# Will this change to a Trainium2 kernel pass its check?

The kernel runs 3 model parts in a row (starcoder3, gmlpb, pe) on the 8 cores of one Trainium2 chip. It is written with Tile and Bass and kept as a source tree under src/, which a build step joins into one file. The check builds it, runs it in the instruction-level simulator with the race detector on, and compares the outputs with a reference. The source before the change passes.

## The change

~~~diff
--- a/src/common/exchange.py
+++ b/src/common/exchange.py
@@ -42,22 +42,32 @@
     def scatter(self, name, out, in_, pattern, after=(), **sizes):
         return self._send(name, out, in_, after, sizes, rearrange=pattern)
     def to_root(self, name, out_of, in_, after=()):
+        return self._direct(name, lambda rank: [(0, out_of(rank), in_)], 16, ROOT_TOTAL, after)
+    def to_group(self, name, parts_of, after=()):
+        near = lambda rank: [(4 * (rank // 4) + r, out, in_) for out, in_ in parts_of(rank) for r in range(4)]
+        n = 16 * len(near(0))
+        return self._direct(name, near, n, n, after)
+    def _direct(self, name, sends_of, most, total, after):
         arrived = Count(self.tc, "x_" + name)
         i, lane = self._lane()
         self.pool.wait(*after)
-        engines = {}
+        local, arrivals = {}, [0] * 8
         for arm in self.pool.e.switch_core_id():
-            rank = arm.logical % 8
-            phys = logical_to_physical_core_id(arm.logical - rank, arm.node_id_4)
-            root, mask = CoreAddress.from_physical(phys), get_dma_mask_from_physical(arm.pa.phys, phys)
-            assert engines.setdefault(rank, mask) == mask
-            self.pool.e.remote_dma(out_of(rank), in_, arrived.sem, lane.sem, root.pnc, root.rid, mask)
-            n = 16 - mask.bit_count()
-            if n:
-                self.pool.e.nop().then_inc(lane.sem, n)
-            if rank:
-                self.pool.e.nop().then_inc(arrived.sem, ROOT_TOTAL)
-        assert sum(m.bit_count() for m in engines.values()) == ROOT_TOTAL
-        self.last[i] = self.read = lane.expect(16)
-        return arrived.expect(ROOT_TOTAL)
+            rank, base = arm.logical % 8, arm.logical - arm.logical % 8
+            engines = 0
+            for to, out, in_ in sends_of(rank):
+                phys = logical_to_physical_core_id(base + to, arm.node_id_4)
+                peer, mask = CoreAddress.from_physical(phys), get_dma_mask_from_physical(arm.pa.phys, phys)
+                self.pool.e.remote_dma(out, in_, arrived.sem, lane.sem, peer.pnc, peer.rid, mask)
+                engines += mask.bit_count()
+                if rank not in local:
+                    arrivals[to] += mask.bit_count()
+            local[rank] = engines
+            if engines < most:
+                self.pool.e.nop().then_inc(lane.sem, most - engines)
+            if total == ROOT_TOTAL and rank:
+                self.pool.e.nop().then_inc(arrived.sem, total)
+        assert all(a == total or not a for a in arrivals), arrivals
+        self.last[i] = self.read = lane.expect(most)
+        return arrived.expect(total)
 
--- a/src/common/rope.py
+++ b/src/common/rope.py
@@ -18,7 +18,7 @@
     done = pe.mark(last)
     wide.give(i, done)
     dve.wait(done)
-    mark = dve.mark(dve.e.tensor_copy(out, half(ps)[:, : tiles * 128]))
+    mark = dve.mark(dve.e.tensor_copy(out.rearrange("f (p t) -> f t p", t=tiles), half(ps)[:, : tiles * 128].rearrange("f (t p) -> f t p", t=tiles)))
     ring.give(b, mark)
     return mark
 def apply(s, rot, rot_ready, q, ready, cos, sin, tables, out, ring, temps):
--- a/src/gmlp/order.py
+++ b/src/gmlp/order.py
@@ -12,17 +12,17 @@
         enter.project(s, b, big)
         if b == 0:
             win0_over = (s.pe, s.pe.n)
-            pos.turn(s, 0, ring, s.act)
+        pos.turn(s, b, ring, s.act)
         enter.send_side(s, b)
         if b == 0:
-            plan.load_wout1(s, 0, s.m["sv"])
+            plan.load_win1(s, (2,), s.m["sv"])
         else:
-            eplan.load(s, ("w_o",), s.m["sv"])
+            eplan.load(s, ("w_q",), s.m["sv"])
         fill(s, 3)
         gate.mix(s, b, big)
         if b == 0:
-            pos.turn(s, 1, ring, s.act)
-            plan.load_wout1(s, 1, s.m["gate"])
+            plan.load_win1(s, (3,), s.m["gate"])
+            plan.load_rest1(s)
             down.pull(s, 0, 4, 1)
         fill(s, 1 if b == 0 else 2)
         out = (s.gX, s.y1)[b]
@@ -31,10 +31,11 @@
             down.own(s, 0, 4, 1)
             down.send_rows(s, 0)
             s.sp.wait(win0_over, (s.pe, s.pe.n))
-            eplan.load(s, ("w_k", "w_q", "w_v"), None)
+            eplan.load(s, ("w_k",), None)
         x = out
+    eplan.load(s, ("w_v",), s.m["gate"])
     gate.send(s, ready[0])
-    eplan.load(s, ("w_up", "w_down"), s.m["gate"])
+    eplan.load(s, ("w_o", "w_up", "w_down"), s.m["all1", 0])
     eplan.load_scales(s)
     s.m["block1_over"] = [(s.pe, s.pe.n), (s.dve, s.dve.n), (s.act, s.act.n)]
 
--- a/src/gmlp/plan.py
+++ b/src/gmlp/plan.py
@@ -36,13 +36,14 @@
     s.m["gsbs"] = []
     for b in (0, 1):
         s.m["gsbs"] += [st.load(s.gs[b], ins[N + f"g_s{b}"].partition_broadcast(128)), st.load(s.bs[b], ins[N + f"b_s{b}"].partition_broadcast(128))]
-    s.m["win", 1] = st.slices(s.win[1], rows(ins[N + "w_in1"]), 1)
-def load_wout1(s, part, after):
-    k = slice(6 * part, 6 * part + 6)
+    load_win1(s, (0, 1), None)
+def load_win1(s, ks, after):
     s.sp.wait(after)
-    s.m.setdefault(("wout", 1), []).append(s.stream.load(s.wout[1][:, k], rows(s.ins[N + "w_out1"])[:, k]))
-    if part == 0:
-        s.m["wpos", 1] = s.stream.load(s.wpos_raw, rows(s.ins[N + "w_pos1"]), s.m["pos_turned", 0])
-    else:
-        s.m["bin", 1] = _rows(s, s.rows_c, s.ins[N + "b_in1"])
+    w = rows(s.ins[N + "w_in1"])
+    for k in ks:
+        s.m.setdefault(("win", 1), []).append(s.stream.load(s.win[1][:, k : k + 1], w[:, k : k + 1]))
+def load_rest1(s):
+    s.m["bin", 1] = _rows(s, s.rows_c, s.ins[N + "b_in1"])
+    s.m["wpos", 1] = s.stream.load(s.wpos_raw, rows(s.ins[N + "w_pos1"]), s.m["pos_turned", 0])
+    s.m["wout", 1] = s.stream.slices(s.wout[1], rows(s.ins[N + "w_out1"]), 6)
 
--- a/src/main.py
+++ b/src/main.py
@@ -3,7 +3,7 @@
 _8 = ("core_a", "core_b", "hbm")
 def input_shard_spec():
     s, p = "starcoder3_", "pe_"
-    spec = {s + n: (None, _8) for n in ("w_q", "w_o", "w_up")}
+    spec = {s + n: (None, _8) for n in ("w_q", "w_k", "w_v", "w_o", "w_up")}
     spec |= {s + n: ("core_a",) for n in ("b_k", "b_v")}
     spec |= {s + n: (_8,) for n in ("b_q", "b_o", "g_m", "b_m", "b_up")}
     spec[s + "w_down"] = (_8, None)
--- a/src/pe/plan.py
+++ b/src/pe/plan.py
@@ -36,7 +36,7 @@
     s.esmall, s.eln = q.take("esmall", [128, 4, TILES], F32), q.take("eln", [128, TILES, 8], F32)
 def load_early(s, after):
     st, ins = s.stream, s.ins
-    s.m["etab"] = [st.load(r, ins[N + n].rearrange("(t p) w -> p t w", p=128), after) for n, r in zip(("cos", "sin"), s.eraw)]
+    s.m["etab"] = [st.load(r, ins[N + n].rearrange("(p t) w -> p t w", p=128), after) for n, r in zip(("cos", "sin"), s.eraw)]
     s.m["ebo"] = st.load(s.ebo, ins[N + "b_o"].unsqueeze(0))
     s.m["ebd"] = st.load(s.rows_c[96:97, :], ins[N + "b_down"].unsqueeze(0))
 def load(s, names, after):
--- a/src/schedule.py
+++ b/src/schedule.py
@@ -33,6 +33,7 @@
     vectors.place(s, g)
     s.cos, s.sin = g.take("cos", [128, 640]), g.take("sin", [128, 640])
     s.eps, s.bq_scaled = g.take("eps", [128, 1], F32), g.take("bq_scaled", [128, 3], F32)
+    s.ga, s.ba = g.take("ga", [128, 24]), g.take("ba", [128, 24])
     early = s.early = region(s, "A")
     s.wide = Ring([early.take(f"wide{i}", [128, 5, 128]) for i in range(2)])
     s.raw_tables = [early.take(n + "_raw", [128, 5, 64]) for n in ("cos", "sin")]
--- a/src/star/first.py
+++ b/src/star/first.py
@@ -7,37 +7,31 @@
     f, b, d = region(s, "F"), region(s, "B"), region(s, "D")
     s.x = Ring([f.take(f"xin{i}", [128, D]) for i in range(4)])
     s.wq = b.take("wq", [128, 24, 384])
-    s.wk, s.wv = s.early.take("wk", [128, 24, 256]), s.early.take("wv", [128, 24, 256])
+    s.wk, s.wv = s.early.take("wk", [128, 24, 32]), s.early.take("wv", [128, 24, 32])
     s.hT = (d.take("hTa", [128, 24, 384]), d.take("hTb", [128, 24, 256]))
     s.x80 = region(s, "D", 18432).take("x80", [80, D])
     s.ln_small = s.early.take("ln_small", [80, 48], F32)
     s.ln_all = s.early.take("ln_all", [128, TILES, 2], F32)
-    s.ga, s.ba = s.early.take("ga", [128, 24]), s.early.take("ba", [128, 24])
 def load_first(s):
-    x = s.ins[N + "x"]
-    count = Count(s.tc, "x80")
+    x, count = s.ins[N + "x"], Count(s.tc, "x80")
     for i in range(TILES):
         e, pid = ((s.sp, s.pid["sp"]), (s.act, s.pid["act"]))[i % 2]
         s.m["x80"] = count.add(e.e.dma_start(out=s.x80[16 * i : 16 * i + 16, :], in_=x[s.ds(pid * 16 + 128 * i, 16), :]), 16)
-    s.m["x"], s.m["wq"], s.m["wkv"] = {}, [], []
+    s.m["x"], s.m["wq"] = {}, []
     for t in range(3):
         _load_x(s, t)
+    by_partition = lambda n: s.ins[N + n].rearrange("(p k) n -> p k n", p=128)
+    s.m["wkv"] = [s.stream.load(t, by_partition(n)) for t, n in ((s.wk, "w_k"), (s.wv, "w_v"))]
 def load_rest(s):
     s.sp.wait(s.m["ln_all"])
-    _load_w(s, 0)
-    _load_w(s, 1)
-    for t in (3, 4):
-        _load_x(s, t)
-        _load_w(s, t - 1)
+    for g in range(4):
+        k = slice(6 * g, 6 * g + 6)
+        s.m["wq"] += [s.stream.load(s.wq[:, k], s.ins[N + "w_q"].rearrange("(p k) n -> p k n", p=128)[:, k])] * 6
+        if g in (1, 2):
+            _load_x(s, g + 2)
 def _load_x(s, t):
     i, slot, free = s.x.open()
     s.m["x"][t] = (i, slot, s.stream.load(slot, s.ins[N + "x"][t * 128 : (t + 1) * 128, :], free))
-def _load_w(s, g):
-    k = slice(6 * g, 6 * g + 6)
-    by_partition = lambda n: s.ins[N + n].rearrange("(p k) n -> p k n", p=128)[:, k]
-    marks = [s.stream.load(t[:, k], by_partition(n)) for t, n in ((s.wk, "w_k"), (s.wv, "w_v"))]
-    s.m["wkv"] += [marks] * 6
-    s.m["wq"] += [s.stream.load(s.wq[:, k], by_partition("w_q"))] * 6
 def stats(s):
     dve, act, sm = s.dve, s.act, s.ln_small
     dve.wait(s.m["x80"])
--- a/src/star/norm2.py
+++ b/src/star/norm2.py
@@ -4,7 +4,7 @@
 from src.common.kit import F32, ALU
 from src.common.plan import region
 from src.common.vectors import col
-from src.star.config import N, CHUNKS, TILES, D
+from src.star.config import N, TILES, D
 def place(s):
     t = region(s, "G", 2304, 2304 + 2560)
     s.norm_st = t.take("norm_st", [128, TILES, 2], F32)
@@ -12,8 +12,7 @@
     s.norm_c = [t.take(f"norm_c{i}", [128, 7], F32) for i in range(TILES)]
     s.hn = Ring([t.take(f"hn{i}", [128, 384]) for i in range(2)])
     s.hown = [s.g.take(f"hown{i}", [128, 3, 128]) for i in range(TILES)]
-    d = region(s, "D")
-    s.h2 = [d.take(f"h2_{c}", [128, 8, 3, n * 128]) for c, (_, n) in enumerate(CHUNKS)]
+    s.h2 = region(s, "D").take("h2", [128, TILES, 8, 3, 128])
 def send_stats(s, t):
     s.m["stats", t] = s.exchange.gather(f"st{t}", s.norm_got[t], s.norm_st[:, t], "R p t -> S p R t", [s.m["x2", t]])
 def normalise(s, t):
@@ -35,8 +34,6 @@
     for m in range(3):
         mark = s.dve.mark(s.dve.e.tensor_scalar(s.hown[t][:, m], half(ps)[:, m * 128 : (m + 1) * 128], col(s, N + "g_m", m), col(s, N + "b_m", m), ALU.mult, ALU.add))
     ring.give(b, mark)
-    c, (f, _) = next((i, x) for i, x in enumerate(CHUNKS) if x[0] <= t < x[0] + x[1])
-    out = s.h2[c][:, :, :, (t - f) * 128 : (t - f + 1) * 128]
-    s.m["h2", t] = s.exchange.gather(f"h{t}", out, s.hown[t], "R p h t -> S p R h t", [mark])
+    s.m["h2", t] = s.exchange.gather(f"h{t}", s.h2[:, t], s.hown[t], "R p h t -> S p R h t", [mark])
     s.m["h_read"] = [*s.m.get("h_read", []), s.exchange.read]
 
--- a/src/star/order.py
+++ b/src/star/order.py
@@ -8,10 +8,10 @@
 def front(s):
     B = s.banks.ring
     s.m["eps"] = s.dve.mark(s.dve.e.memset(s.eps, 1e-5))
+    first.load_first(s)
     _small_loads(s)
     s.act.wait(s.m["eps"])
     s.act.e.activation(s.ln_small[:, 47:48], s.eps[:80], ACT.Sqrt)
-    first.load_first(s)
     vectors.load(s)
     consts.build(s)
     s.turn_ring = B(5, 6, 7)
@@ -20,6 +20,7 @@
         s.m["tables"] = rope.table(s, raw, s.m["tables_raw"], 5, 64, True, s.wide, s.turn_ring, o)
     for t in range(3):
         first.normalise(s, t)
+    qkv.own_weights(s)
     for t in range(3):
         first.turn(s, t)
     vectors.turn(s, s.turn_ring)
@@ -28,13 +29,13 @@
     first.gain(s, 0)
     accs = [B(j).take(s.pe) for j in range(4)]
     for k in range(24):
-        if k % 6 == 0:
-            qkv.own_weights(s, k // 6)
         qkv.chunk(s, 0, k, accs)
         if k in (4, 10):
             t = 3 if k == 4 else 4
             first.normalise(s, t)
             first.turn(s, t)
+    out.load(s, s.pid["sp"])
+    up.load(s, [s.m["tables"], s.m["ln_read"], s.m["wkv_own"], (s.dve, s.m["xn", 4][1])])
     s.m["rows_gone"] = [(s.dve, s.dve.n), (s.pe, s.pe.n)]
     first.gain(s, 1, 4)
     qkv.send_kv(s, 0, *accs[3], B(3))
@@ -44,8 +45,6 @@
     accs = B(0, 1)
     s.score_ring, s.flip_ring, s.mix_ring = B(2, 3, 4), B(5, 6), B(7)
     qkv.send_kv(s, 1, *next(qkv.block(s, 1, None, accs)), accs)
-    out.load(s, s.pid["sp"])
-    up.load(s, [s.m["tables"], s.m["ln_read"], *s.m["rows_gone"], s.m["acc", 0, 2], s.m["kv", 1]])
     units = _units(s)
     for j in range(3):
         for acc in qkv.block(s, 1, j, accs):
@@ -66,7 +65,7 @@
     for t, n in ((s.ga, "g_a"), (s.ba, "b_a")):
         raw.add(s.act.e.dma_start(out=t, in_=s.ins[N + n].rearrange("(p k) -> p k", p=128)), 16)
     for t, n in zip(s.raw_tables, ("cos", "sin")):
-        s.m["tables_raw"] = raw.add(s.act.e.dma_start(out=t, in_=s.ins[N + n].rearrange("(t p) w -> p t w", p=128)), 16)
+        s.m["tables_raw"] = raw.add(s.act.e.dma_start(out=t, in_=s.ins[N + n].rearrange("(p t) w -> p t w", p=128)), 16)
 def _units(s):
     for u in range(18):
         if u < 15:
--- a/src/star/qkv.py
+++ b/src/star/qkv.py
@@ -13,25 +13,22 @@
     s.rope_a, s.rope_b = (Ring([g.take(f"rope_{n}{i}", [128, 384]) for i in range(2)]) for n in "ab")
     s.x2s = region(s, "G", at).take("x2s", [80, 8, 384])
     c = region(s, "B", 18432)
-    s.wkv_own = c.take("wkv_own", [128, 24, 4, 16])
+    s.wkv_own = c.take("wkv_own", [128, 24, 64])
     s.kv_own = [c.take(f"kv_own{p}", [128, n // 2]) for p, (_, n) in enumerate(PASSES)]
-    s.kv_all = [c.take(f"kv_all{p}", [128, 8, n // 2]) for p, (_, n) in enumerate(PASSES)]
-def own_weights(s, g):
-    k = slice(6 * g, 6 * g + 6)
-    s.dve.wait(*s.m["wkv"][6 * g])
+    s.kv_all = [c.take(f"kv_all{p}", [128, 2, 2, n // 2]) for p, (_, n) in enumerate(PASSES)]
+def own_weights(s):
+    s.dve.wait(*s.m["wkv"])
     for i, w in enumerate((s.wk, s.wv)):
-        own = w[:, k].rearrange("p k (g c) -> p k g c", g=2)[:, :, :, s.ds(s.pid["dve"] * 16, 16)]
-        mark = s.dve.mark(s.dve.e.tensor_copy(s.wkv_own[:, k, 2 * i : 2 * i + 2], own))
-    s.m["wkv_own"] = [*s.m.get("wkv_own", []), *[mark] * 6]
+        s.m["wkv_own"] = s.dve.mark(s.dve.e.tensor_copy(s.wkv_own[:, :, 32 * i : 32 * i + 32], w))
 def _kv(s, p, k, ps):
     n = PASSES[p][1] // 2
-    w = s.wkv_own[:, k].rearrange("p a c -> p (a c)")
+    w = s.wkv_own[:, k]
     for h in range(2):
         last = s.pe.e.matmul(ps[64 * h : 64 * h + 64, :n], lhsT=w, rhs=s.hT[p][:, k, h * n : (h + 1) * n], start=k == 0, stop=k == 23)
     return last
 def chunk(s, p, k, accs):
     pe = s.pe
-    pe.wait(s.m["h", p][k], s.m["wkv_own"][k], s.m["wq"][k])
+    pe.wait(s.m["h", p][k], s.m["wkv_own"], s.m["wq"][k])
     n = PASSES[p][1]
     last = _kv(s, p, k, accs[3][1])
     if k == 23:
@@ -59,18 +56,19 @@
     s.dve.wait(s.m["kv", p])
     mark = s.dve.mark(s.dve.e.tensor_copy(s.kv_own[p], ps[:, :n]))
     ring.give(i, mark)
-    s.m["kv_all", p] = s.exchange.gather(f"kv{p}", s.kv_all[p], s.kv_own[p], "R (b p) t -> S (R p) b t", [mark], p=16)
+    def parts_of(rank):
+        to = slice(32 * (rank % 4), 32 * (rank % 4) + 32)
+        return [(s.kv_all[p][to, v, h], s.kv_own[p][64 * h + 32 * v : 64 * h + 32 * v + 32, :]) for v in range(2) for h in range(2)]
+    s.m["kv_all", p] = s.exchange.to_group(f"kv{p}", parts_of, [mark])
     s.m["kv_read", p] = s.exchange.read
 def receive_kv(s, p):
     act, (t0, n) = s.act, PASSES[p]
     act.wait(s.m["kv_all", p], s.m["vec"])
-    every = s.kv_all[p].rearrange("p (h v g) t -> p h v g t", h=2, v=2)
-    group = s.ds(s.pid["act"] // 4, 1)
+    whole = s.kv_all[p].rearrange("p v h t -> p v (h t)")
     slot, k = s.rope_s.take(act)
-    cut = lambda ap: ap.rearrange("p (h t) -> p h t", h=2)
-    mark = act.mark(act.e.activation(cut(k[:, :n]), every[:, :, 0, group].squeeze(2), ACT.Identity, bias=col(s, N + "b_k"), scale=1.0))
+    mark = act.mark(act.e.activation(k[:, :n], whole[:, 0], ACT.Identity, bias=col(s, N + "b_k"), scale=1.0))
     s.m["raw_qk", p, None] = (slot, k, mark)
-    s.m["vT", p] = act.mark(act.e.activation(cut(s.vT[:, t0 : t0 + n]), every[:, :, 1, group].squeeze(2), ACT.Identity, bias=col(s, N + "b_v"), scale=1.0))
+    s.m["vT", p] = act.mark(act.e.activation(s.vT[:, t0 : t0 + n], whole[:, 1], ACT.Identity, bias=col(s, N + "b_v"), scale=1.0))
 def evacuate(s, p, j, i, ps, ring):
     n, act = PASSES[p][1], s.act
     act.wait(s.m["acc", p, j], s.m["vec"])
--- a/src/star/up.py
+++ b/src/star/up.py
@@ -16,7 +16,7 @@
     pe.wait(*(s.m["h2", t] for t in range(f, f + n)))
     for k in range(24):
         pe.wait(s.m["wu"][k])
-        last = pe.e.matmul(ps[:, :w], lhsT=s.wu[:, k, m * 128 : (m + 1) * 128], rhs=s.h2[c][:, k // 3, k % 3], start=k == 0, stop=k == 23)
+        last = pe.e.matmul(ps[:, :w], lhsT=s.wu[:, k, m * 128 : (m + 1) * 128], rhs=s.h2[:, f : f + n, k // 3, k % 3], start=k == 0, stop=k == 23)
     done = pe.mark(last)
     act.wait(done)
     s.m["hid", c] = act.mark(act.e.activation(s.hid[:, m, t0 : t0 + w], ps[:, :w], ACT.Gelu_apprx_tanh, bias=col(s, N + "b_up", m), scale=1.0))
~~~

## Review

The diff replaces to_root's body with _direct in src/common/exchange.py and adds to_group, which expects a fixed count, 16 per send, on arrived and lane; an assertion compares the sums of the DMA masks with it on the arrived side. This read starts from that hunk: how are lanes taken, what does the exchange wait on, and what do the gathers around it use as their semaphore and increment?

~~~text
$ cat -n src/common/exchange.py | sed -n '1,70p'
1	from concourse.replica_groups import CoreAddress, get_dma_mask_from_physical, logical_to_physical_core_id
2	from src.common.clock import Count
3	from src.common.kit import ALU
4	ALL = [list(range(8))]
5	LANES = 6
6	ROOT_TOTAL = 96
7	class Exchange:
8	    def __init__(self, tc, pool):
9	        self.tc, self.pool, self.n = tc, pool, 0
10	        self.lanes = [Count(tc, f"sent{i}") for i in range(LANES)]
11	        self.last, self.reads = [None] * LANES, []
12	    def _lane(self):
13	        i = self.n % LANES
14	        self.n += 1
15	        self.pool.wait(self.last[i])
16	        return i, self.lanes[i]
17	    def _send(self, name, out, in_, after, sizes, **form):
18	        arrived = Count(self.tc, "x_" + name)
19	        barrier = {} if self.n else dict(bir_kernel_barrier=ALL)
20	        i, lane = self._lane()
21	        self.pool.wait(*after)
22	        self.pool.e.remote_dma_broadcast_einops(out, in_, arrived.sem, lane.sem, sizes=sizes or None, **form, **barrier)
23	        self.last[i] = self.read = lane.expect(self.pool.e.remote_dma_broadcast_local_sem_inc)
24	        return arrived.expect(16)
25	    def signal(self, name, after=()):
26	        arrived = Count(self.tc, "x_" + name)
27	        i, lane = self._lane()
28	        self.pool.wait(*after)
29	        ins = self.pool.e.remote_sem_update_broadcast(arrived.sem, lane.sem).ins
30	        self.last[i] = lane.expect(ins.local_sem_inc())
31	        return arrived.expect(ins.remote_sem_inc())
32	    def pull(self, name, out, in_, pattern, ready, **sizes):
33	        read = Count(self.tc, "x_" + name)
34	        i, lane = self._lane()
35	        self.pool.wait(ready)
36	        ins = self.pool.e.remote_dma_broadcast_einops(out, in_, read.sem, lane.sem, reduce=pattern, op=ALU.add, sizes=sizes or None).ins
37	        self.last[i] = lane.expect(self.pool.e.remote_dma_broadcast_local_sem_inc)
38	        self.reads.append(read.expect(ins.remote_sem_inc()))
39	        return self.last[i], self.reads[-1]
40	    def gather(self, name, out, in_, pattern, after=(), **sizes):
41	        return self._send(name, out, in_, after, sizes, repeat=pattern)
42	    def scatter(self, name, out, in_, pattern, after=(), **sizes):
43	        return self._send(name, out, in_, after, sizes, rearrange=pattern)
44	    def to_root(self, name, out_of, in_, after=()):
45	        arrived = Count(self.tc, "x_" + name)
46	        i, lane = self._lane()
47	        self.pool.wait(*after)
48	        engines = {}
49	        for arm in self.pool.e.switch_core_id():
50	            rank = arm.logical % 8
51	            phys = logical_to_physical_core_id(arm.logical - rank, arm.node_id_4)
52	            root, mask = CoreAddress.from_physical(phys), get_dma_mask_from_physical(arm.pa.phys, phys)
53	            assert engines.setdefault(rank, mask) == mask
54	            self.pool.e.remote_dma(out_of(rank), in_, arrived.sem, lane.sem, root.pnc, root.rid, mask)
55	            n = 16 - mask.bit_count()
56	            if n:
57	                self.pool.e.nop().then_inc(lane.sem, n)
58	            if rank:
59	                self.pool.e.nop().then_inc(arrived.sem, ROOT_TOTAL)
60	        assert sum(m.bit_count() for m in engines.values()) == ROOT_TOTAL
61	        self.last[i] = self.read = lane.expect(16)
62	        return arrived.expect(ROOT_TOTAL)
~~~

exchange.py showed gathers count 16 on a private Count, barrier only when n is 0 (line 19), and lanes reused after last[i]. Open hazards: 256-count to_group masks, early up.load and out.load, ga and ba in g, split win1 loads. From the diff's region calls: which tiles share regions A, B, D, F and G, at which offsets?

~~~text
$ grep -rnE 'region\(|\.take\("(w|h|x|ga|kv|vT|qT|k|p|e)[a-zA-Z0-9_]*", |take\(f"(h|x|w|e)' src
src/pe/plan.py:7:    f, a, c, b = region(s, "F"), region(s, "A"), region(s, "C", 6144), region(s, "B")
src/pe/plan.py:10:    s.emixall = c.take("emixall", [128, 8, T])
src/pe/plan.py:11:    s.els = c.take("els", [128, 128])
src/pe/plan.py:12:    s.ehT, s.eh2, s.ex2s = a.take("ehT", [128, 8, T]), a.take("eh2", [128, 8, T]), a.take("ex2s", [48, 8, 128])
src/pe/plan.py:14:    s.ev = a.take("ev", [128, TILES, 128])
src/pe/plan.py:15:    s.exn = Ring([a.take(f"exn{i}", [128, 512]) for i in range(2)])
src/pe/plan.py:16:    s.epT = Ring([a.take(f"epT{i}", [128, TILES, T]) for i in range(2)])
src/pe/plan.py:18:    s.emix, s.ehown = a.take("emix", [128, T]), a.take("ehown", [128, T])
src/pe/plan.py:19:    s.ex2, s.exown = a.take("ex2", [128, TILES, 128]), a.take("exown", [128, TILES, 128])
src/pe/plan.py:20:    s.ehid = a.take("ehid", [128, 4, T])
src/pe/plan.py:21:    s.ehn = Ring([a.take(f"ehn{i}", [128, 128]) for i in range(2)])
src/pe/plan.py:22:    s.ejunk = a.take("ejunk", [128, 128])
src/pe/plan.py:23:    s.epart, s.egot, s.y2 = b.take("epart", [128, TILES, D]), b.take("egot", [128, 8, D]), b.take("y2", [48, D])
src/pe/plan.py:24:    s.elm = region(s, "E", 28672).take("elm", [48, D])
src/pe/plan.py:25:    s.ebo = region(s, "F", 24 * 1024 + 1536).take("ebo", [1, 128])
src/pe/plan.py:28:    g = region(s, "G", 2304, 4864)
src/pe/plan.py:29:    s.ecos, s.esin = g.take("ecos", [128, T]), g.take("esin", [128, T])
src/pe/plan.py:30:    s.eraw = [g.take(f"eraw{i}", [128, TILES, 32]) for i in range(2)]
src/pe/plan.py:31:    q = region(s, "G", s.xown_byte, s.xown_byte + 4096)
src/pe/plan.py:32:    r = region(s, "G", s.xown_byte + 8192, s.q_byte)
src/pe/plan.py:33:    s.ewide = Ring([r.take("ewide0", [128, TILES, 128])])
src/pe/plan.py:34:    s.e_rope = [Ring([x.take(f"erope_{n}{i}", [128, T]) for i in range(2)]) for n, x in zip("sab", (q, q, r))]
src/pe/plan.py:35:    s.est, s.egot_st, s.etot = q.take("est", [128, TILES, 2], F32), q.take("egot_st", [128, 8, TILES, 2], F32), q.take("etot", [128, TILES, 2], F32)
src/pe/plan.py:36:    s.esmall, s.eln = q.take("esmall", [128, 4, TILES], F32), q.take("eln", [128, TILES, 8], F32)
src/schedule.py:31:    g = s.g = region(s, "G")
src/schedule.py:35:    s.eps, s.bq_scaled = g.take("eps", [128, 1], F32), g.take("bq_scaled", [128, 3], F32)
src/schedule.py:36:    early = s.early = region(s, "A")
src/schedule.py:37:    s.wide = Ring([early.take(f"wide{i}", [128, 5, 128]) for i in range(2)])
src/common/plan.py:12:def region(s, span, first=0, last=None):
src/gmlp/plan.py:5:    f, c, a = region(s, "F"), region(s, "C", 6144), region(s, "A")
src/gmlp/plan.py:6:    s.win = [f.take("win0", [128, 4, 3072]), a.take("win1", [128, 4, 3072])]
src/gmlp/plan.py:7:    s.wout = [c.take("wout0", [128, 12, 512]), a.take("wout1", [128, 12, 512])]
src/gmlp/plan.py:8:    d = region(s, "D")
src/gmlp/plan.py:9:    s.wpos_raw = d.take("wpos_raw", [128, 4, 512])
src/gmlp/plan.py:10:    old = region(s, "G", s.xown_byte)
src/gmlp/plan.py:16:    s.gate, s.gpT = d.take("gate", [64, 8, 192]), d.take("gpT", [128, 12, 64])
src/gmlp/plan.py:19:    s.rows_a, s.rows_c = d.take("rows_a", [128, 1024]), region(s, "D", 28672).take("rows_c", [128, 1024])
src/gmlp/plan.py:20:    s.y1 = region(s, "D", 27648).take("y1", [64, 512])
src/star/down.py:7:    s.wd = region(s, "B").take("wd", [128, 6, D])
src/star/down.py:8:    e = region(s, "E")
(71 lines in all)
~~~

The grep, cut at 40 of 71 lines, showed region A holding early, win1, wout1 and pe tiles, F holding win0, and the pe plan carving F, A, C and B; most of star's placements were cut off. From the eplan.load hunk: at which bytes do w_q, w_k, w_v, w_o, w_up and w_down land, and what does load wait on?

~~~text
$ cat -n src/pe/plan.py | sed -n '1,70p'
1	from src.common import softmax
2	from src.common.clock import Ring
3	from src.common.kit import F32, rows
4	from src.common.plan import region
5	from src.pe.config import N, T, D, TILES
6	def place(s):
7	    f, a, c, b = region(s, "F"), region(s, "A"), region(s, "C", 6144), region(s, "B")
8	    s.ew = {n: f.take("e" + n, [128, k, m]) for n, k, m in (("w_k", 8, 128), ("w_q", 8, 128), ("w_v", 8, 128), ("w_o", 8, 128), ("w_up", 8, 512), ("w_down", 4, D))}
9	    s.all1 = c.take("all1", [128, 4, 512])
10	    s.emixall = c.take("emixall", [128, 8, T])
11	    s.els = c.take("els", [128, 128])
12	    s.ehT, s.eh2, s.ex2s = a.take("ehT", [128, 8, T]), a.take("eh2", [128, 8, T]), a.take("ex2s", [48, 8, 128])
13	    s.eq, s.ek, s.evT = (a.take(n, [128, T]) for n in ("eq", "ek", "evT"))
14	    s.ev = a.take("ev", [128, TILES, 128])
15	    s.exn = Ring([a.take(f"exn{i}", [128, 512]) for i in range(2)])
16	    s.epT = Ring([a.take(f"epT{i}", [128, TILES, T]) for i in range(2)])
17	    s.e_soft = softmax.rings(a, "esm", T)
18	    s.emix, s.ehown = a.take("emix", [128, T]), a.take("ehown", [128, T])
19	    s.ex2, s.exown = a.take("ex2", [128, TILES, 128]), a.take("exown", [128, TILES, 128])
20	    s.ehid = a.take("ehid", [128, 4, T])
21	    s.ehn = Ring([a.take(f"ehn{i}", [128, 128]) for i in range(2)])
22	    s.ejunk = a.take("ejunk", [128, 128])
23	    s.epart, s.egot, s.y2 = b.take("epart", [128, TILES, D]), b.take("egot", [128, 8, D]), b.take("y2", [48, D])
24	    s.elm = region(s, "E", 28672).take("elm", [48, D])
25	    s.ebo = region(s, "F", 24 * 1024 + 1536).take("ebo", [1, 128])
26	    s.all2 = s.nc.dram_tensor("all2", [T, D], s.y2.dtype)
27	    s.out1 = s.nc.dram_tensor("out1", [512, 512], s.y2.dtype)
28	    g = region(s, "G", 2304, 4864)
29	    s.ecos, s.esin = g.take("ecos", [128, T]), g.take("esin", [128, T])
30	    s.eraw = [g.take(f"eraw{i}", [128, TILES, 32]) for i in range(2)]
31	    q = region(s, "G", s.xown_byte, s.xown_byte + 4096)
32	    r = region(s, "G", s.xown_byte + 8192, s.q_byte)
33	    s.ewide = Ring([r.take("ewide0", [128, TILES, 128])])
34	    s.e_rope = [Ring([x.take(f"erope_{n}{i}", [128, T]) for i in range(2)]) for n, x in zip("sab", (q, q, r))]
35	    s.est, s.egot_st, s.etot = q.take("est", [128, TILES, 2], F32), q.take("egot_st", [128, 8, TILES, 2], F32), q.take("etot", [128, TILES, 2], F32)
36	    s.esmall, s.eln = q.take("esmall", [128, 4, TILES], F32), q.take("eln", [128, TILES, 8], F32)
37	def load_early(s, after):
38	    st, ins = s.stream, s.ins
39	    s.m["etab"] = [st.load(r, ins[N + n].rearrange("(t p) w -> p t w", p=128), after) for n, r in zip(("cos", "sin"), s.eraw)]
40	    s.m["ebo"] = st.load(s.ebo, ins[N + "b_o"].unsqueeze(0))
41	    s.m["ebd"] = st.load(s.rows_c[96:97, :], ins[N + "b_down"].unsqueeze(0))
42	def load(s, names, after):
43	    s.sp.wait(after)
44	    for n in names:
45	        s.m["e", n] = s.stream.slices(s.ew[n], rows(s.ins[N + n]), 8)
46	def load_scales(s):
47	    s.m["els"] = s.stream.load(s.els, s.ins[N + "ls_a"].partition_broadcast(128))
48	    s.m["elm"] = s.stream.load(s.elm, s.ins[N + "ls_m"].partition_broadcast(48), s.m["mixall_read"])
49	def store_y1(s):
50	    s.m["out1"] = s.stream.load(s.out1[:, :].rearrange("(i p) f -> p i f", p=128), s.all1, [s.m["all1", 0], s.m["all1", 3]])
~~~

pe/plan.py showed the six weights stacked in F from byte 0 in order k, q, v, o, up, down, over win0, and load itself making sp wait on its after argument before it calls the stream. From the diff's order.py hunks: where is win0_over awaited relative to each eplan.load, and is all1,0 set by then?

~~~text
$ cat -n src/gmlp/order.py | sed -n '1,60p'
1	from src.gmlp import enter, gate, plan, pos
2	from src.pe import plan as eplan
3	from src.star import down
4	from src.star.order import fill
5	def run(s):
6	    ring, big = s.banks.ring(1, 2), s.banks.ring(3, 4)
7	    x, ready = s.y0[:64, :512], s.m["y0", 0]
8	    for b in (0, 1):
9	        enter.norm_in(s, b, x, ready)
10	        fill(s, 2 if b else 5)
11	        enter.turn(s, b, ring)
12	        enter.project(s, b, big)
13	        if b == 0:
14	            win0_over = (s.pe, s.pe.n)
15	            pos.turn(s, 0, ring, s.act)
16	        enter.send_side(s, b)
17	        if b == 0:
18	            plan.load_wout1(s, 0, s.m["sv"])
19	        else:
20	            eplan.load(s, ("w_o",), s.m["sv"])
21	        fill(s, 3)
22	        gate.mix(s, b, big)
23	        if b == 0:
24	            pos.turn(s, 1, ring, s.act)
25	            plan.load_wout1(s, 1, s.m["gate"])
26	            down.pull(s, 0, 4, 1)
27	        fill(s, 1 if b == 0 else 2)
28	        out = (s.gX, s.y1)[b]
29	        ready = [gate.leave(s, b, ring, x, out)]
30	        if b == 0:
31	            down.own(s, 0, 4, 1)
32	            down.send_rows(s, 0)
33	            s.sp.wait(win0_over, (s.pe, s.pe.n))
34	            eplan.load(s, ("w_k", "w_q", "w_v"), None)
35	        x = out
36	    gate.send(s, ready[0])
37	    eplan.load(s, ("w_up", "w_down"), s.m["gate"])
38	    eplan.load_scales(s)
39	    s.m["block1_over"] = [(s.pe, s.pe.n), (s.dve, s.dve.n), (s.act, s.act.n)]
~~~

From the diff's load_win1 and load_rest1 hunk: what did the win,1 and wout,1 marks look like before, in which bytes of D do wpos_raw and rows_c lie, and what is loaded ahead of them on the stream?

~~~text
$ cat -n src/gmlp/plan.py | sed -n '1,60p'
1	from src.common.kit import BF, F32, rows
2	from src.common.plan import region
3	from src.gmlp.config import N
4	def place(s):
5	    f, c, a = region(s, "F"), region(s, "C", 6144), region(s, "A")
6	    s.win = [f.take("win0", [128, 4, 3072]), a.take("win1", [128, 4, 3072])]
7	    s.wout = [c.take("wout0", [128, 12, 512]), a.take("wout1", [128, 12, 512])]
8	    d = region(s, "D")
9	    s.wpos_raw = d.take("wpos_raw", [128, 4, 512])
10	    old = region(s, "G", s.xown_byte)
11	    s.posT = [old.take(f"posT{b}", [128, 4, 512]) for b in (0, 1)]
12	    s.gX = d.take("gX", [64, 512], F32)
13	    s.gxn, s.ghT = d.take("gxn", [64, 512]), d.take("ghT", [128, 4, 64])
14	    s.uv = d.take("uv", [128, 1536])
15	    s.sv, s.mixed = d.take("sv", [128, 4, 192]), d.take("mixed", [128, 4, 192])
16	    s.gate, s.gpT = d.take("gate", [64, 8, 192]), d.take("gpT", [128, 12, 64])
17	    s.gs = [d.take(f"gs{b}", [128, 192]) for b in (0, 1)]
18	    s.bs = [d.take(f"bs{b}", [128, 192]) for b in (0, 1)]
19	    s.rows_a, s.rows_c = d.take("rows_a", [128, 1024]), region(s, "D", 28672).take("rows_c", [128, 1024])
20	    s.y1 = region(s, "D", 27648).take("y1", [64, 512])
21	    s.gsm, s.gtmp = d.take("gsm", [128, 48], F32), d.take("gtmp", [64, 512], F32)
22	    s.bin_rows, s.bout_rows = [s.rows_a, s.rows_c], [s.rows_a[96:97, :512], s.rows_a[96:97, 512:]]
23	def load_first(s, after):
24	    st, ins = s.stream, s.ins
25	    s.m["win", 0] = st.slices(s.win[0], rows(ins[N + "w_in0"]), 1, after)
26	    s.m["wout", 0] = st.slices(s.wout[0], rows(ins[N + "w_out0"]), 6)
27	def _rows(s, out, b):
28	    return [s.stream.load(out[32 * i : 32 * i + 1, :], b[i * 1024 : (i + 1) * 1024].unsqueeze(0)) for i in range(3)]
29	def load_second(s, up_over, quiet):
30	    st, ins = s.stream, s.ins
31	    s.sp.wait(*up_over)
32	    s.m["bin", 0] = _rows(s, s.rows_a, ins[N + "b_in0"])
33	    s.sp.wait(*quiet)
34	    s.m["wpos", 0] = st.load(s.wpos_raw, rows(ins[N + "w_pos0"]))
35	    s.m["bout"] = [st.load(s.bout_rows[b], ins[N + f"b_out{b}"].unsqueeze(0)) for b in (0, 1)]
36	    s.m["gsbs"] = []
37	    for b in (0, 1):
38	        s.m["gsbs"] += [st.load(s.gs[b], ins[N + f"g_s{b}"].partition_broadcast(128)), st.load(s.bs[b], ins[N + f"b_s{b}"].partition_broadcast(128))]
39	    s.m["win", 1] = st.slices(s.win[1], rows(ins[N + "w_in1"]), 1)
40	def load_wout1(s, part, after):
41	    k = slice(6 * part, 6 * part + 6)
42	    s.sp.wait(after)
43	    s.m.setdefault(("wout", 1), []).append(s.stream.load(s.wout[1][:, k], rows(s.ins[N + "w_out1"])[:, k]))
44	    if part == 0:
45	        s.m["wpos", 1] = s.stream.load(s.wpos_raw, rows(s.ins[N + "w_pos1"]), s.m["pos_turned", 0])
46	    else:
47	        s.m["bin", 1] = _rows(s, s.rows_c, s.ins[N + "b_in1"])
~~~

gmlp/order.py line 33 puts win0_over before the weights; gmlp/plan.py lines 9 to 22 place wpos_raw, rows_c and y1 in D. all1,0 was not shown. From to_group, which narrows an eight-core gather: into which regions do the star sends go, and what else lies there?

~~~text
$ grep -rnE 'exchange\.(gather|scatter|to_|signal|pull)|region\(|\b[abcdefgto]\.take\(|early\.take' src/star
src/star/down.py:7:    s.wd = region(s, "B").take("wd", [128, 6, D])
src/star/down.py:8:    e = region(s, "E")
src/star/down.py:9:    one = e.take("part1", [128, TILES, 1024])
src/star/down.py:10:    s.bd80 = region(s, "E").take("bd80", [80, D])
src/star/down.py:11:    s.part = [region(s, "E", 10240).take("part0", [128, TILES, 512]), one, e.take("part2", [128, TILES, 1536])]
src/star/down.py:13:    s.red = [region(s, "E", at).take("red0", [80, 512]), region(s, "E", at + 1024).take("red1", [80, 1024])]
src/star/down.py:14:    s.y0 = region(s, "C").take("y0", [80, D])
src/star/down.py:15:    s.got = region(s, "D").take("got", [80, 8, 1536])
src/star/down.py:21:    s.m["x2s"] = s.exchange.scatter("x2", s.x2s, s.x2, "R (S p) i f -> S (i p) R f", [s.m["x2", t] for t in range(TILES)])
src/star/down.py:45:    s.m["ready", g, t0] = s.exchange.signal(f"rdy{g}_{t0}", [m for (_, t), m in s.m["partial", g].items() if t0 <= t < t0 + n])
src/star/down.py:48:    done, read = s.exchange.pull(f"dn{g}_{t0}", s.red[g][16 * t0 : 16 * (t0 + n)], s.part[g][:, t0 : t0 + n], "R (S p) i f -> S (i p) f", s.m["ready", g, t0])
src/star/down.py:62:    s.m["got", j] = s.exchange.scatter(f"dn{j}", s.got[:, :, at], s.part[2][:, :, at], "R (S p) i f -> S (i p) R f", [*marks, after])
src/star/down.py:74:    s.m["all0", g] = s.exchange.to_root(f"y0_{g}", lambda rank: out[rank], s.y0[:, f * 512 : (f + w) * 512], s.m["y0", g])
src/star/first.py:7:    f, b, d = region(s, "F"), region(s, "B"), region(s, "D")
src/star/first.py:8:    s.x = Ring([f.take(f"xin{i}", [128, D]) for i in range(4)])
src/star/first.py:9:    s.wq = b.take("wq", [128, 24, 384])
src/star/first.py:10:    s.wk, s.wv = s.early.take("wk", [128, 24, 256]), s.early.take("wv", [128, 24, 256])
src/star/first.py:11:    s.hT = (d.take("hTa", [128, 24, 384]), d.take("hTb", [128, 24, 256]))
src/star/first.py:12:    s.x80 = region(s, "D", 18432).take("x80", [80, D])
src/star/first.py:13:    s.ln_small = s.early.take("ln_small", [80, 48], F32)
src/star/first.py:14:    s.ln_all = s.early.take("ln_all", [128, TILES, 2], F32)
src/star/first.py:15:    s.ga, s.ba = s.early.take("ga", [128, 24]), s.early.take("ba", [128, 24])
src/star/first.py:53:    s.m["ln_all"] = s.exchange.gather("ln", s.ln_all, sm[:, 36:38], "R (i p) c -> S (R p) i c", [ready], p=16)
src/star/norm2.py:9:    t = region(s, "G", 2304, 2304 + 2560)
src/star/norm2.py:10:    s.norm_st = t.take("norm_st", [128, TILES, 2], F32)
src/star/norm2.py:11:    s.norm_got = [t.take(f"norm_got{i}", [128, 8, 2], F32) for i in range(TILES)]
src/star/norm2.py:12:    s.norm_c = [t.take(f"norm_c{i}", [128, 7], F32) for i in range(TILES)]
src/star/norm2.py:13:    s.hn = Ring([t.take(f"hn{i}", [128, 384]) for i in range(2)])
src/star/norm2.py:14:    s.hown = [s.g.take(f"hown{i}", [128, 3, 128]) for i in range(TILES)]
src/star/norm2.py:15:    d = region(s, "D")
src/star/norm2.py:16:    s.h2 = [d.take(f"h2_{c}", [128, 8, 3, n * 128]) for c, (_, n) in enumerate(CHUNKS)]
src/star/norm2.py:18:    s.m["stats", t] = s.exchange.gather(f"st{t}", s.norm_got[t], s.norm_st[:, t], "R p t -> S p R t", [s.m["x2", t]])
src/star/norm2.py:40:    s.m["h2", t] = s.exchange.gather(f"h{t}", out, s.hown[t], "R p h t -> S p R h t", [mark])
src/star/up.py:6:    s.wu = region(s, "A").take("wu", [128, 24, 768])
src/star/up.py:7:    q = region(s, "G", s.q_byte)
src/star/attend.py:7:    f = region(s, "F")
src/star/attend.py:9:    s.pT = Ring([f.take(f"pT{i}", [128, 4, 3, 128]) for i in range(2)])
src/star/attend.py:10:    s.mix = [f.take(f"mix{t}", [128, 3, 128]) for t in range(TILES)]
src/star/attend.py:11:    e = region(s, "E")
src/star/attend.py:12:    s.mixall = [e.take(f"mixall{t}", [128, 8, 3, 128]) for t in range(TILES)]
(55 lines in all)
~~~

The star grep left kv_all and kv_own out of its cut, and put mixall in E, early tiles and wu both in A, and x in F with mix. Exchange lanes and arrivals use Count, imported from src/common/clock.py at line 2. From that import: how do Count.add and Count.expect form marks, what does a Ring slot wait for, and is there a ceiling on counts?

~~~text
$ cat -n src/common/clock.py | sed -n '1,75p'
1	class Count:
2	    def __init__(self, tc, name):
3	        self.name, self.sem, self.n = name, tc.alloc_semaphore(name), 0
4	    def add(self, ins, by=1):
5	        ins.then_inc(self.sem, by)
6	        return self.expect(by)
7	    def expect(self, by):
8	        self.n += by
9	        return (self, self.n)
10	class Clock(Count):
11	    def __init__(self, tc, engine, name):
12	        super().__init__(tc, name)
13	        self.e, self.seen = engine, {}
14	    def wait(self, *marks):
15	        for mark in marks:
16	            if mark is None:
17	                continue
18	            if isinstance(mark, list):
19	                self.wait(*mark)
20	                continue
21	            count, n = mark
22	            if self.seen.get(count.name, 0) < n:
23	                self.e.wait_ge(count.sem, n)
24	                self.seen[count.name] = n
25	    def mark(self, ins):
26	        return self.add(ins)
27	class Ring:
28	    def __init__(self, slots):
29	        self.slots, self.credit, self.n = slots, [[] for _ in slots], 0
30	    def take(self, clock):
31	        i, slot, marks = self.open()
32	        clock.wait(*marks)
33	        return i, slot
34	    def open(self):
35	        i = self.n % len(self.slots)
36	        self.n += 1
37	        marks, self.credit[i] = self.credit[i], None
38	        assert marks is not None, "the slot's last readers come later in the program"
39	        return i, self.slots[i], marks
40	    def give(self, i, *marks):
41	        self.credit[i] = [*(self.credit[i] or []), *marks]
~~~

clock.py showed marks as (count, n), wait skipping levels already seen on lines 21 to 24, Ring handing slots by give and open, and no ceiling. From the earlier up.load over region A, where early lies: who still touches early tiles, and where does wo lie?

~~~text
$ grep -rnE 'early|s\.wide|raw_tables|ln_all|ln_small|\bwo\b|rope\.table|"xn"|SPANS|span|rope_s|x2s =|def slices|def load\(|"wout"|"win"|"all1"|xown_byte =|q_byte =' src
src/pe/plan.py:9:    s.all1 = c.take("all1", [128, 4, 512])
src/pe/plan.py:12:    s.ehT, s.eh2, s.ex2s = a.take("ehT", [128, 8, T]), a.take("eh2", [128, 8, T]), a.take("ex2s", [48, 8, 128])
src/pe/plan.py:37:def load_early(s, after):
src/pe/plan.py:42:def load(s, names, after):
src/pe/plan.py:50:    s.m["out1"] = s.stream.load(s.out1[:, :].rearrange("(i p) f -> p i f", p=128), s.all1, [s.m["all1", 0], s.m["all1", 3]])
src/pe/enter.py:8:    s.pool.wait(s.m["all1", 0], s.m["block1_over"])
src/pe/enter.py:12:    dve.wait(s.m["all1", 0], s.m["block1_over"])
src/pe/qkv.py:8:        s.m["etables"] = rope.table(s, raw, s.m["etab"], TILES, 32, False, s.ewide, ring, out)
src/schedule.py:36:    early = s.early = region(s, "A")
src/schedule.py:37:    s.wide = Ring([early.take(f"wide{i}", [128, 5, 128]) for i in range(2)])
src/schedule.py:38:    s.raw_tables = [early.take(n + "_raw", [128, 5, 64]) for n in ("cos", "sin")]
src/schedule.py:42:    s.q_byte = g.at_ - g.first
src/common/stream.py:8:    def load(self, out, in_, after=()):
src/common/stream.py:15:    def slices(self, out, in_, step, after=()):
src/common/plan.py:3:SPANS = {
src/common/plan.py:12:def region(s, span, first=0, last=None):
src/common/plan.py:13:    a, b = SPANS[span]
src/common/vectors.py:12:def load(s):
src/build.py:158:def load(name):
src/gmlp/gate.py:49:    pe.wait(s.m["wout", b], s.m["bout"])
src/gmlp/gate.py:64:        s.m["all1", first] = s.exchange.gather(f"y1_{first}", out, in_, "R (i p) f -> S (R p) i f", [ready], p=16)
src/gmlp/plan.py:25:    s.m["win", 0] = st.slices(s.win[0], rows(ins[N + "w_in0"]), 1, after)
src/gmlp/plan.py:26:    s.m["wout", 0] = st.slices(s.wout[0], rows(ins[N + "w_out0"]), 6)
src/gmlp/plan.py:39:    s.m["win", 1] = st.slices(s.win[1], rows(ins[N + "w_in1"]), 1)
src/gmlp/plan.py:43:    s.m.setdefault(("wout", 1), []).append(s.stream.load(s.wout[1][:, k], rows(s.ins[N + "w_out1"])[:, k]))
src/gmlp/enter.py:34:        pe.wait(s.m["ghT"], s.m["win", b], s.m["bin", b])
src/star/down.py:17:def load(s, after):
src/star/first.py:10:    s.wk, s.wv = s.early.take("wk", [128, 24, 256]), s.early.take("wv", [128, 24, 256])
src/star/first.py:13:    s.ln_small = s.early.take("ln_small", [80, 48], F32)
src/star/first.py:14:    s.ln_all = s.early.take("ln_all", [128, TILES, 2], F32)
src/star/first.py:15:    s.ga, s.ba = s.early.take("ga", [128, 24]), s.early.take("ba", [128, 24])
src/star/first.py:26:    s.sp.wait(s.m["ln_all"])
src/star/first.py:42:    dve, act, sm = s.dve, s.act, s.ln_small
src/star/first.py:53:    s.m["ln_all"] = s.exchange.gather("ln", s.ln_all, sm[:, 36:38], "R (i p) c -> S (R p) i c", [ready], p=16)
src/star/first.py:57:    dve.wait(s.m["ln_all"], loaded)
src/star/first.py:60:        s.m["xn", t] = dve.mark(dve.e.tensor_scalar(c, c, s.ln_all[:, t, 0:1], s.ln_all[:, t, 1:2], ALU.subtract, ALU.mult))
src/star/first.py:64:        last = _turn(s, t, piece, x.rearrange("p (q k) -> p k q", k=24), s.m["xn", t])
src/star/order.py:13:    s.act.e.activation(s.ln_small[:, 47:48], s.eps[:80], ACT.Sqrt)
src/star/order.py:19:    for raw, o in zip(s.raw_tables, (s.cos, s.sin)):
src/star/order.py:20:        s.m["tables"] = rope.table(s, raw, s.m["tables_raw"], 5, 64, True, s.wide, s.turn_ring, o)
(60 lines in all)
~~~

Early's holders in A are wide, raw_tables, wk, wv, ln_small, ln_all, ga, ba (first.py 10 to 15, schedule.py 36 to 38); xn is a dve mark (first.py 60). All1,0 is set in gate.py 64; wo was not shown. From the out.load hunk, now ahead of rows_gone: what does load in out.py wait on, and where does its weight lie?

~~~text
$ cat -n src/star/out.py | sed -n '1,60p'
1	from concourse import bass
2	from src.common.kit import ALU, ACT, rows
3	from src.common.plan import region
4	from src.star.config import N, TILES
5	def place(s):
6	    c, g = region(s, "C"), s.g
7	    s.wo = c.take("wo", [128, 24, 384])
8	    s.xown_byte = g.at_ - g.first
9	    s.xown = g.take("xown", [128, TILES, 384])
10	    s.x2 = g.take("x2", [128, TILES, 384])
11	    tail = region(s, "F", 24 * 1024)
12	    s.bo = tail.take("bo", [1, 384])
13	    s.junk = tail.take("junk", [128, 384])
14	def load(s, pid):
15	    st, x = s.stream, s.ins[N + "x"].rearrange("(t p) n -> p t n", p=128)
16	    s.m["xown"] = st.load(s.xown, x[:, :, bass.ds(pid * 384, 384)])
17	    s.m["bo"] = st.load(s.bo, s.ins[N + "b_o"].unsqueeze(0))
18	    s.m["wo"] = st.slices(s.wo, rows(s.ins[N + "w_o"]), 12)
19	def tile(s, t, ring):
20	    pe, dve, act = s.pe, s.dve, s.act
21	    b, ps = ring.take(pe)
22	    pe.wait(s.m["bo"], s.m["ones"])
23	    pe.e.matmul(ps[:, :384], lhsT=s.c["ones"][:1, :], rhs=s.bo, start=True, stop=False)
24	    pe.wait(s.m["mixall", t])
25	    for k in range(24):
26	        pe.wait(s.m["wo"][k])
27	        last = pe.e.matmul(ps[:, :384], lhsT=s.mixall[t][:, k // 3, k % 3], rhs=s.wo[:, k], start=False, stop=k == 23)
28	        if k % 8 == 7 and k < 23:
29	            yield
30	    done = pe.mark(last)
31	    st = s.norm_st[:, t]
32	    dve.wait(done, s.m["xown"])
33	    x2 = dve.mark(dve.e.scalar_tensor_tensor(s.x2[:, t], ps[:, :384], 1.0, s.xown[:, t], ALU.mult, ALU.add, accum_out=st[:, 0:1]))
34	    ring.give(b, x2)
35	    act.wait(x2, s.m.get(("x2", t - 1)))
36	    s.m["x2", t] = act.mark(act.e.activation(s.junk, s.x2[:, t], ACT.Square, accum_out=st[:, 1:2]))
37	    yield
~~~

out.py showed load waits on nothing of its own, lines 14 to 18, with wo in C from byte 0; it names neither rows_gone nor kv. Still open: other star tenants of A and C, wu's readers, and the three-axis rhs of h2. From the up.py hunk: which star lines use regions A, C or early, which read h2, and what rhs shapes exist?

~~~text
$ grep -rnE 'region\(s, "[AC]"|early|\bh2\b|rhs=|def load|load_rest|ln_read|kv_read|s\.ga\b|wu\b.*slices' src/star
src/star/down.py:14:    s.y0 = region(s, "C").take("y0", [80, D])
src/star/down.py:17:def load(s, after):
src/star/down.py:36:        last = pe.e.matmul(ps, lhsT=s.hid[:, k, t * 128 : (t + 1) * 128], rhs=s.wd[:, k, j * 512 : (j + 1) * 512], start=k == 0, stop=k == 5)
src/star/first.py:10:    s.wk, s.wv = s.early.take("wk", [128, 24, 256]), s.early.take("wv", [128, 24, 256])
src/star/first.py:13:    s.ln_small = s.early.take("ln_small", [80, 48], F32)
src/star/first.py:14:    s.ln_all = s.early.take("ln_all", [128, TILES, 2], F32)
src/star/first.py:15:    s.ga, s.ba = s.early.take("ga", [128, 24]), s.early.take("ba", [128, 24])
src/star/first.py:16:def load_first(s):
src/star/first.py:25:def load_rest(s):
src/star/first.py:54:    s.m["ln_read"] = s.exchange.read
src/star/first.py:87:        s.m["h", p].append(e.mark(e.e.tensor_scalar(h, h, s.ga[:, k : k + 1], s.ba[:, k : k + 1], ALU.mult, ALU.add)))
src/star/norm2.py:16:    s.h2 = [d.take(f"h2_{c}", [128, 8, 3, n * 128]) for c, (_, n) in enumerate(CHUNKS)]
src/star/norm2.py:39:    out = s.h2[c][:, :, :, (t - f) * 128 : (t - f + 1) * 128]
src/star/norm2.py:40:    s.m["h2", t] = s.exchange.gather(f"h{t}", out, s.hown[t], "R p h t -> S p R h t", [mark])
src/star/order.py:27:    first.load_rest(s)
src/star/order.py:48:    up.load(s, [s.m["tables"], s.m["ln_read"], *s.m["rows_gone"], s.m["acc", 0, 2], s.m["kv", 1]])
src/star/order.py:66:    for t, n in ((s.ga, "g_a"), (s.ba, "b_a")):
src/star/order.py:103:    down.load(s, [s.m["h2", 4], *s.m["mixall_read"], *(s.m["acc", 1, j] for j in range(3)), s.m["vT", 1], s.m["kv_read", 1]])
src/star/order.py:121:    eplan.load_early(s, up_over)
src/star/up.py:6:    s.wu = region(s, "A").take("wu", [128, 24, 768])
src/star/up.py:9:def load(s, after):
src/star/up.py:10:    s.m["wu"] = s.stream.slices(s.wu, rows(s.ins[N + "w_up"]), 4, after)
src/star/up.py:16:    pe.wait(*(s.m["h2", t] for t in range(f, f + n)))
src/star/up.py:19:        last = pe.e.matmul(ps[:, :w], lhsT=s.wu[:, k, m * 128 : (m + 1) * 128], rhs=s.h2[c][:, k // 3, k % 3], start=k == 0, stop=k == 23)
src/star/attend.py:24:    pe.e.matmul(ps[:, :n], lhsT=s.q[:, h, t * 128 : (t + 1) * 128], rhs=s.k[:, r0 * 128 : r0 * 128 + n], start=True, stop=False)
src/star/attend.py:26:        pe.e.matmul(ps[:, :128], lhsT=s.c["ident"], rhs=s.c["edge"], start=False, stop=False)
src/star/attend.py:27:    last = pe.e.matmul(ps[:, n - 128 : n], lhsT=s.c["ident"], rhs=s.c["diag"], start=False, stop=True)
src/star/attend.py:51:        last = pe.e.matmul(ps[:, :384], lhsT=s.v[:, r0 + k], rhs=pT[:, k], start=k == 0, stop=k == nb - 1)
src/star/qkv.py:30:        last = s.pe.e.matmul(ps[64 * h : 64 * h + 64, :n], lhsT=w, rhs=s.hT[p][:, k, h * n : (h + 1) * n], start=k == 0, stop=k == 23)
src/star/qkv.py:40:        last = pe.e.matmul(accs[j][1][:, :n], lhsT=s.wq[:, k, j * 128 : (j + 1) * 128], rhs=s.hT[p][:, k], start=k == 0, stop=k == 23)
src/star/qkv.py:52:            last = pe.e.matmul(ps[:, :n], lhsT=s.wq[:, k, j * 128 : (j + 1) * 128], rhs=s.hT[p][:, k], start=k == 0, stop=k == 23)
src/star/qkv.py:63:    s.m["kv_read", p] = s.exchange.read
src/star/out.py:6:    c, g = region(s, "C"), s.g
src/star/out.py:14:def load(s, pid):
src/star/out.py:23:    pe.e.matmul(ps[:, :384], lhsT=s.c["ones"][:1, :], rhs=s.bo, start=True, stop=False)
src/star/out.py:27:        last = pe.e.matmul(ps[:, :384], lhsT=s.mixall[t][:, k // 3, k % 3], rhs=s.wo[:, k], start=False, stop=k == 23)
~~~

Star's A tenants are first.py's early tiles and wu (up.py 6), with raw and wide on order.py 19 to 20; no other star line names A or early. C holds wo and y0. From to_group's total of 256, sixteen sends of 16: does get_dma_mask_from_physical give sixteen engines for every pair inside a group of four?

~~~text
$ grep -rnE 'def get_dma_mask_from_physical|def get_dma_mask|def logical_to_physical_core_id|mask|0xF|0x[0-9A-Fa-f]{4}|// 4|% 4|return' lib/concourse/replica_groups.py
(library or docs, not printed)
~~~

The lines seen did not show sixteen engines for every pair inside a group of four, so that stays likely. From the schedule.py hunk adding ga and ba to g: what lies in region G around offsets 2304 to 4864, and what bounds does region enforce?

~~~text
$ grep -rnE '"[A-G]": |SPANS|\bg\.take\(|at_\b|assert |region\(s, "G"|\bat = ' src
src/pe/plan.py:28:    g = region(s, "G", 2304, 4864)
src/pe/plan.py:29:    s.ecos, s.esin = g.take("ecos", [128, T]), g.take("esin", [128, T])
src/pe/plan.py:30:    s.eraw = [g.take(f"eraw{i}", [128, TILES, 32]) for i in range(2)]
src/pe/plan.py:31:    q = region(s, "G", s.xown_byte, s.xown_byte + 4096)
src/pe/plan.py:32:    r = region(s, "G", s.xown_byte + 8192, s.q_byte)
src/schedule.py:31:    g = s.g = region(s, "G")
src/schedule.py:34:    s.cos, s.sin = g.take("cos", [128, 640]), g.take("sin", [128, 640])
src/schedule.py:35:    s.eps, s.bq_scaled = g.take("eps", [128, 1], F32), g.take("bq_scaled", [128, 3], F32)
src/schedule.py:42:    s.q_byte = g.at_ - g.first
src/common/clock.py:38:        assert marks is not None, "the slot's last readers come later in the program"
src/common/arena.py:9:        assert nc.sbuf_base >= self.start + SBUF_BYTES
src/common/arena.py:15:        assert byte % 32 == 0 and byte + n <= SBUF_BYTES, (name, byte, n)
src/common/arena.py:16:        assert name not in self.names, name
src/common/arena.py:23:        self.arena, self.first, self.last, self.at_ = arena, first, last, first
src/common/arena.py:28:        t = self.arena.at(name, self.at_, shape, dtype)
src/common/arena.py:29:        self.at_ += (n + 31) // 32 * 32
src/common/arena.py:30:        assert self.at_ <= self.last, (name, self.at_, self.last)
src/common/arena.py:33:        self.at_ = self.first
src/common/banks.py:15:        assert marks is not None, "the bank's last reader comes later in the program"
src/common/plan.py:3:SPANS = {
src/common/plan.py:4:    "G": (0, 30),
src/common/plan.py:5:    "A": (30, 66),
src/common/plan.py:6:    "B": (66, 102),
src/common/plan.py:7:    "C": (102, 120),
src/common/plan.py:8:    "D": (120, 150),
src/common/plan.py:9:    "E": (150, 180),
src/common/plan.py:10:    "F": (180, 206),
src/common/plan.py:13:    a, b = SPANS[span]
src/common/exchange.py:53:            assert engines.setdefault(rank, mask) == mask
src/common/exchange.py:60:        assert sum(m.bit_count() for m in engines.values()) == ROOT_TOTAL
src/build.py:85:        at = f"{path_of(self.name)}:{getattr(n, 'lineno', 0)}"
src/build.py:87:            assert isinstance(n.ctx, ast.Load) and n.lineno == n.end_lineno, f"{at}: not supported"
src/gmlp/plan.py:10:    old = region(s, "G", s.xown_byte)
src/star/down.py:12:    at = 25600
src/star/down.py:30:    at = 512 * (j - GROUPS[g][0])
src/star/down.py:60:    at = slice(512 * (j - 3), 512 * (j - 2))
src/star/norm2.py:9:    t = region(s, "G", 2304, 2304 + 2560)
src/star/norm2.py:14:    s.hown = [s.g.take(f"hown{i}", [128, 3, 128]) for i in range(TILES)]
src/star/up.py:7:    q = region(s, "G", s.q_byte)
src/star/qkv.py:10:    s.q, s.k, s.vT, s.v = (g.take(n, sh) for n, sh in (("q", [128, 3, T]), ("k", [128, T]), ("vT", [128, T]), ("v", [128, 5, 128])))
(47 lines in all)
~~~

The grep showed G spanning 30 KB with 32-byte rounding and an assertion on overflow (plan.py 4, arena.py 29 to 30). norm2's region t and pe's region g are bounded by 2304 and 4864, while hown comes from s.g and pe's q starts at xown_byte and r at xown_byte + 8192; ga and ba follow cos, sin, eps and bq_scaled. Full G use and cos's exact start were not shown. Does the changed kernel pass the check?

## Verdict

1. The change narrows kv to groups of four, loads wo and wu earlier, splits win1, regroups table tokens and merges h2.
2. A: before, rows_gone, acc and kv guarded wu over early tiles. Now tables follows the PE reads of wide, wkv_own follows wk and wv, xn 4 follows ln_all (first.py 60), and ln_read covers ln_small; ga and ba leave A.
3. C: out.py 14 to 18 shows wo without a wait of its own before and after, and the move passes no sp wait, so moving it removes none. The greps show no earlier tenant of C.
4. kv: rows 64h+32v match kv_own. Total 256 needs 16 engines on each of 16 sends; this is likely but open. Lanes are reused only after last (exchange.py 15). B's reload waits on acc 1, vT 1 and kv_read 1 (order.py 103).
5. gmlp: win1 and wout1 stay whole waits (enter.py 34, gate.py 49). F weights follow win0_over. wpos 1 precedes pos.turn 1 and all1,0 is set by gate.send, so sp likely has no cycle.
6. D: tile t of h2 starts at 6144t, so both old chunks keep their spans.
7. G: 128 extra bytes; arena.py 30 would refuse overflow, and the full sum is open. The three-axis rhs in up.py is also open, likely accepted.
8. The heaviest risk is the 256 count; it likely comes out met.

Forecast: passes.

## The check

~~~text
tile_stack_starcoder3_gmlpb_pe.py: 39 modules, 1624 lines
Relative error of output 0 in the simulator: 5.284e-03
Relative error of output 1 in the simulator: 7.830e-03
Relative error of output 2 in the simulator: 8.526e-03
1 passed
~~~

## What the pass rests on

The changed kernel passed with no race reported. The diff's up.load list ends in the xn 4 mark, which seems to guard ln_all in A now that rows_gone is gone from it. From first.py line 60 and that list: who issues stream loads, and does the stream itself wait on something that would already imply xn 4?

~~~text
$ cat -n src/common/stream.py | sed -n '1,30p'
1	from src.common.clock import Count
2	RING = 10
3	class Stream:
4	    def __init__(self, tc, sp):
5	        self.sp, self.n = sp, 0
6	        self.lanes = [Count(tc, f"lane{i}") for i in range(RING)]
7	        self.last = [None] * RING
8	    def load(self, out, in_, after=()):
9	        lane = self.n % RING
10	        self.sp.wait(self.last[lane], *after)
11	        mark = self.lanes[lane].add(self.sp.e.dma_start(out=out, in_=in_), 16)
12	        self.last[lane] = mark
13	        self.n += 1
14	        return mark
15	    def slices(self, out, in_, step, after=()):
16	        marks, total = [], out.shape[1]
17	        for k in range(0, total, step):
18	            n = min(step, total - k)
19	            marks += [self.load(out[:, k : k + n], in_[:, k : k + n], after)] * n
20	        return marks
~~~

The diff's up.load list is to be weighed against the rest of front in src/star/order.py, which line 48 of the old file showed calling it. From that hunk: where do the normalise of tiles 3 and 4, own_weights and load_rest stand before up.load?

~~~text
$ cat -n src/star/order.py | sed -n '8,62p'
8	def front(s):
9	    B = s.banks.ring
10	    s.m["eps"] = s.dve.mark(s.dve.e.memset(s.eps, 1e-5))
11	    first.load_first(s)
12	    _small_loads(s)
13	    s.act.wait(s.m["eps"])
14	    s.act.e.activation(s.ln_small[:, 47:48], s.eps[:80], ACT.Sqrt)
15	    vectors.load(s)
16	    consts.build(s)
17	    s.turn_ring = B(5, 6, 7)
18	    first.stats(s)
19	    for raw, o in zip(s.raw_tables, (s.cos, s.sin)):
20	        s.m["tables"] = rope.table(s, raw, s.m["tables_raw"], 5, 64, True, s.wide, s.turn_ring, o)
21	    for t in range(3):
22	        first.normalise(s, t)
23	    qkv.own_weights(s)
24	    for t in range(3):
25	        first.turn(s, t)
26	    vectors.turn(s, s.turn_ring)
27	    qkv.scale_bias(s)
28	    first.load_rest(s)
29	    first.gain(s, 0)
30	    accs = [B(j).take(s.pe) for j in range(4)]
31	    for k in range(24):
32	        qkv.chunk(s, 0, k, accs)
33	        if k in (4, 10):
34	            t = 3 if k == 4 else 4
35	            first.normalise(s, t)
36	            first.turn(s, t)
37	    out.load(s, s.pid["sp"])
38	    up.load(s, [s.m["tables"], s.m["ln_read"], s.m["wkv_own"], (s.dve, s.m["xn", 4][1])])
39	    s.m["rows_gone"] = [(s.dve, s.dve.n), (s.pe, s.pe.n)]
40	    first.gain(s, 1, 4)
41	    qkv.send_kv(s, 0, *accs[3], B(3))
42	    for j in range(3):
43	        qkv.evacuate(s, 0, j, *accs[j], B(j))
44	        qkv.rotate(s, 0, j, s.turn_ring)
45	    accs = B(0, 1)
46	    s.score_ring, s.flip_ring, s.mix_ring = B(2, 3, 4), B(5, 6), B(7)
47	    qkv.send_kv(s, 1, *next(qkv.block(s, 1, None, accs)), accs)
48	    units = _units(s)
49	    for j in range(3):
50	        for acc in qkv.block(s, 1, j, accs):
51	            if j == 0 and acc is None and "w_kv" not in s.m:
52	                s.m["w_kv"] = True
53	                qkv.receive_kv(s, 0)
54	                qkv.rotate(s, 0, None, s.flip_ring)
55	                qkv.turn_v(s, (0, 1, 2), s.flip_ring)
56	            next(units)
57	        qkv.evacuate(s, 1, j, *acc, accs)
58	        qkv.rotate(s, 1, j, s.flip_ring)
59	    qkv.receive_kv(s, 1)
60	    qkv.rotate(s, 1, None, s.flip_ring)
61	    qkv.turn_v(s, (3, 4), s.flip_ring)
62	    s.attention = units
~~~

stream.py lines 8 to 14 showed loads issued on sp, waiting on the lane's previous load and on after, and no dve mark; order.py line 38 follows the normalise of tiles 3 and 4 on line 35. Does removing the xn 4 mark make the kernel fail?

The xn 4 mark in up.load (src/star/order.py line 38) keeps the wu loads out of region A until dve has read ln_all for tiles 3 and 4. The tables and wkv_own marks come from dve work placed before those two tiles (lines 20 and 23), and stream lanes wait on earlier loads. Without the mark, the wu slice over ln_all, likely the second, has no order against the normalise reads, so a data race should be reported.

~~~diff
--- a/src/star/order.py
+++ b/src/star/order.py
@@ -35,7 +35,7 @@
             first.normalise(s, t)
             first.turn(s, t)
     out.load(s, s.pid["sp"])
-    up.load(s, [s.m["tables"], s.m["ln_read"], s.m["wkv_own"], (s.dve, s.m["xn", 4][1])])
+    up.load(s, [s.m["tables"], s.m["ln_read"], s.m["wkv_own"]])
     s.m["rows_gone"] = [(s.dve, s.dve.n), (s.pe, s.pe.n)]
     first.gain(s, 1, 4)
     qkv.send_kv(s, 0, *accs[3], B(3))
~~~

The build likely succeeds and the simulated run fails with a RaceCondition between an sp load into wu and a dve read of ln_all in normalise, first.py near line 60.

~~~text
tile_stack_starcoder3_gmlpb_pe.py: 39 modules, 1624 lines
E   concourse.bass_interp.WorkerRaceCondition: Worker process crashed during simulation: 1 (exit code 1), 2 (exit code 1), 3 (exit code 1), 4 (exit code 1), 5 (exit code 1), 6 (exit code 1), 7 (exit code 1), 8 (exit code 1)
E   Worker 1 raised bass_rust.RaceCondition: Single-core race (core 0)
E   WRITE(timed_kernel/wu_174) without proper synchronization with prior op READ(timed_kernel/ln_all_131) which is DVE instruction #34, but this WRITE is only synchronized with DVE instructions through #26. The current op is SDMA packets on HWDGE queue of SP (qSPDynamicHW) engines 0,1,2,3,4,5,6,7,8,9,10,11,12,13,14,15 (#39 on engine 0).
E   Prior Instruction I-588 : DVE TensorScalarPtr out=[dt.bfloat16@timed_kernel/xin3_123_set+2048:[[3072, 128], [1, 1024]]] in=[dt.bfloat16@timed_kernel/xin3_123_set+2048:[[3072, 128], [1, 1024]], dt.float32@timed_kernel/ln_all_131_set+6:[[10, 128], [1, 1]], dt.float32@timed_kernel/ln_all_131_set+7:[[10, 128], [1, 1]]] op0=AluOpType.subtract reverse0=False op1=AluOpType.mult reverse1=False apply_transpose=False is_tensor_scalar_addr=False is_scalar_tensor_tensor=False is_tensor_tensor_scan=False negate_second_output=False  update:S[dve]++1 layer=timed_kernel
E   Current Instruction I-790 :  SP DMACopy wait:S[lane6]>=16 out=[dt.bfloat16@timed_kernel/wu_174_set+3072:[[18432, 128], [768, 4], [1, 768]]] in=[dt.bfloat16@starcoder3_w_up_set+393216:[[768, 128], [98304, 4], [1, 768]]] queue=qSPDynamicHW mode=Copy oob_is_err=True cce_op=AluOpType.bypass single_packet=False ant_dge_precooked=True  update:S[lane6]+=16 layer=timed_kernel
E   Prior READ AP: PhysicalAccessPattern(ap=[[10, 128], [1, 1]], offset=6, dtype=dt.float32, dynamic_ap_info=None, memref='timed_kernel/ln_all_131', memsetref='timed_kernel/ln_all_131_set', shape_register=None, bass_ap=None)
E   Current WRITE AP: PhysicalAccessPattern(ap=[[18432, 128], [768, 4], [1, 768]], offset=3072, dtype=dt.bfloat16, dynamic_ap_info=None, memref='timed_kernel/wu_174', memsetref='timed_kernel/wu_174_set', shape_register=None, bass_ap=None)
E   Shadow view of prior READ:258
E   Shadow view of current WRITE:505
E   Prior Instruction Traceback:
E     File "test_sim_stack_starcoder3_gmlpb_pe.py", line 1161, in test_tile_stack_starcoder3_gmlpb_pe
E       _rtest()
E     File "test_sim_stack_starcoder3_gmlpb_pe.py", line 867, in test_tile_stack_starcoder3_gmlpb_pe
E       _ret = tile_stack_starcoder3_gmlpb_pe_kernel(tc, ins, outs)
E     File "src/main.py:17, in tile_stack_starcoder3_gmlpb_pe_kernel
E       schedule__run(tc, {k: whole(v) for k, v in ins.items()}, [whole(o) for o in outs])
E     File "src/schedule.py:23, in schedule__run
E       star_order__front(s)
E     File "src/star/order.py:35, in star_order__front
E       star_first__normalise(s, t)
E     File "src/star/first.py:54, in star_first__normalise
E       s.m["xn", t] = dve.mark(dve.e.tensor_scalar(c, c, s.ln_all[:, t, 0:1], s.ln_all[:, t, 1:2], common_kit__ALU.subtract, common_kit__ALU.mult))
E   Current Instruction Traceback:
E     File "test_sim_stack_starcoder3_gmlpb_pe.py", line 1161, in test_tile_stack_starcoder3_gmlpb_pe
E       _rtest()
E     File "test_sim_stack_starcoder3_gmlpb_pe.py", line 867, in test_tile_stack_starcoder3_gmlpb_pe
E       _ret = tile_stack_starcoder3_gmlpb_pe_kernel(tc, ins, outs)
E     File "src/main.py:17, in tile_stack_starcoder3_gmlpb_pe_kernel
E       schedule__run(tc, {k: whole(v) for k, v in ins.items()}, [whole(o) for o in outs])
E     File "src/schedule.py:23, in schedule__run
E       star_order__front(s)
E     File "src/star/order.py:38, in star_order__front
E       star_up__load(s, [s.m["tables"], s.m["ln_read"], s.m["wkv_own"]])
E     File "src/star/up.py:10, in star_up__load
E       s.m["wu"] = s.stream.slices(s.wu, common_kit__rows(s.ins[star_config__N + "w_up"]), 4, after)
E     File "src/common/stream.py:19, in slices
E       marks += [self.load(out[:, k : k + n], in_[:, k : k + n], after)] * n
E     File "src/common/stream.py:11, in load
E       mark = self.lanes[lane].add(self.sp.e.dma_start(out=out, in_=in_), 16)
E   caused by RuntimeError: in instruction I-790: OpDebugInfo(OpDebugInfoData { op_name: None, tensorizer_id: None, filename: Some("tile_stack_starcoder3_gmlpb_pe.py"), lineno: Some(208), bass_funcname: Some("common_stream__Stream.load"), kernel_name: Some("test_tile_stack_starcoder3_gmlpb_pe:timed_kernel"), 
E   (The other workers' errors are in this exception's `raised`, and on stderr.)
1 failed
~~~

## Why

wu is loaded over region A, where first.py placed ln_all. In src/star/order.py the change takes rows_gone, acc 0 2 and kv 1 out of the up.load list and adds wkv_own and the dve mark xn 4, which follows the normalise reads of ln_all. With xn 4 in the list the check passed. With only that mark removed, it ended in RaceCondition: the second wu slice was ordered with DVE through instruction 26, while the ln_all read of tile 3 was instruction 34. The runs do not isolate the 256 count of to_group, the kv layout or the gmlp load order.

Loading wu over ln_all held where sp waited for a dve mark covering the last normalise, and failed where the latest dve mark it had waited for came before the normalise of tile 3.

Read before the verdict: src/common/exchange.py:1-70, src/pe/plan.py:1-70, src/gmlp/order.py:1-60, src/gmlp/plan.py:1-60, src/common/clock.py:1-75, src/star/out.py:1-60.
